# Will this change to a Trainium2 kernel pass its check?

The kernel runs 3 model parts in a row (dcn, ernie, nllbd) on the 8 cores of one Trainium2 chip. It is written with Tile and Bass and kept as a source tree under src/, which a build step joins into one file. The check builds it, runs it in the instruction-level simulator with the race detector on, and compares the outputs with a reference. The source before the change passes.

## The change

~~~diff
--- a/src/dcn/output.py
+++ b/src/dcn/output.py
@@ -18,8 +18,10 @@
         for name in ("yB", "yE"):
             mark = added(k, s, name, banks)
         s.done(mark, k["tmp"], k["bias_sum"], *(k.bank(b) for b in banks))
-def interleave(t):
-    return t.rearrange("t (h p c) -> t h c p", p=128, c=4)
+def in_order(t):
+    return t.rearrange("t (h c p) -> t h p c", c=4, p=128)
+def by_feature(t):
+    return t.rearrange("t (h p c) -> t h p c", p=128, c=4)
 def rows_of_e(k, bank):
     nc, y = k.nc, k["yE"]
     with k.section("rows E", reads=["ident"]) as s:
@@ -28,7 +30,7 @@
             t = nc.tensor.transpose(out[:64, c * 128 : c * 128 + 128], y[:, c, :], k["ident"][:, :])
         turned = s.PE.mark(t)
         s.wait(k.act, turned)
-        copied = s.ACT.mark(nc.scalar.copy(interleave(k["rowsE"][:, :]), out[:64, :512].rearrange("t (h c p) -> t h c p", h=1, c=4)))
+        copied = s.ACT.mark(nc.scalar.copy(by_feature(k["rowsE"][:, :]), in_order(out[:64, :512])))
         s.done(turned, y)
         s.done(copied, bank, k["rowsE"])
 def store_e(k, root):
@@ -45,7 +47,7 @@
                 t = nc.tensor.transpose(out[:n, at : at + 128], y[:, 2 * pair + h, c * n : c * n + n], k["ident"][:, :])
         turned = s.PE.mark(t)
         s.wait(k.act, turned)
-        copied = s.ACT.mark(nc.scalar.copy(interleave(rows[:n, :]), out[:n, :].rearrange("t (h c p) -> t h c p", h=2, c=4)))
+        copied = s.ACT.mark(nc.scalar.copy(by_feature(rows[:n, :]), in_order(out[:n, :])))
         s.done(turned, y)
         s.done(copied, bank, rows)
     first = 256 + wave.first + n * pair
--- a/src/ernie/plan.py
+++ b/src/ernie/plan.py
@@ -42,10 +42,10 @@
             at(12),
             ("sq_yA", "a_qkv", "a_qkv", [128, 8, 256], BF),
             ("rstdA", "a_qkv", "a_qkv", [128, 256], F32),
-            ("csA", "a_qkv", "a_qkv", [128, 2, 256], F32),
+            ("csA", "a_qkv", "a_qkv", [128, 2, 256], BF),
             ("rawA", "a_qkv", "a_qkv", [128, 3, 256], BF),
             ("vTA", "a_qkv", "a_qkv", [128, 256], BF),
-            ("prodA", "a_qkv", "a_qkv", [128, 6, 256], F32),
+            ("prodA", "a_qkv", "a_qkv", [128, 6, 256], BF),
         ),
         (
             at(12),
@@ -78,9 +78,9 @@
         (
             at(8),
             ("rstdB", "a_attn", "a_o", [128, 512], F32),
-            ("csB", "a_attn", "a_o", [128, 2, 512], F32),
+            ("csB", "a_attn", "a_o", [128, 2, 512], BF),
             *((f"rawB{i}", "a_attn", "a_o", [128, 512], BF) for i in range(3)),
-            ("prodB", "a_attn", "a_o", [128, 2, 512], F32),
+            ("prodB", "a_attn", "a_o", [128, 2, 512], BF),
         ),
         (at(8), ("partsB", "a_mlp", "end", [128, 8, 512], BF)),
         (
--- a/src/ernie/tokens.py
+++ b/src/ernie/tokens.py
@@ -1,6 +1,7 @@
 from concourse import mybir
 from src.common import norm
 from src.common.arena import BF
+from src.dcn.output import by_feature, in_order
 ADD, MUL = mybir.AluOpType.add, mybir.AluOpType.mult
 F = mybir.ActivationFunctionType
 def sum_parts(k, w, s, bank):
@@ -46,8 +47,7 @@
             t = nc.tensor.transpose(turned[:n, c * 128 : c * 128 + 128], y1[:, c, :], k["ident"][:, :])
         ready = s.PE.mark(t)
         s.wait(k.act, ready)
-        view = lambda ap, order: ap.rearrange(order, h=2, c=4)
-        copied = s.ACT.mark(nc.scalar.copy(view(out[:, :], "t (h p c) -> t h c p"), view(turned[:n, :], "t (h c p) -> t h c p")))
+        copied = s.ACT.mark(nc.scalar.copy(by_feature(out[:, :]), in_order(turned[:n, :])))
         s.done(ready, y1)
         s.done(copied, bank, out)
 
--- a/src/nllbd/mlp.py
+++ b/src/nllbd/mlp.py
@@ -66,7 +66,7 @@
         s.done(copied, total, turned, y2T, rows)
 def order(k):
     with k.section("y2 order") as s:
-        out = k["y2out"][:, :].rearrange("t (h p c) -> t h c p", h=2, c=4)
-        source = k["root2"][:, :, :].rearrange("t (h c) p -> t h c p", h=2)
+        out = k["y2out"][:, :].rearrange("t (h p c) -> t h p c", h=2, c=4)
+        source = k["root2"][:, :, :].rearrange("t (h c) p -> t h p c", h=2)
         s.done(s.DVE.mark(k.nc.vector.tensor_copy(out, source)), k["y2out"], k["root2"])
 
--- a/src/schedule.py
+++ b/src/schedule.py
@@ -40,30 +40,27 @@
     project.scales(k, A, k.bank(3))
     output.join_rest(k, sums)
     project.wave_a(k, A)
+    project.values(k, A, k.bank(0))
+    attend_a.weights(k, A)
     with exchange.gather(k, k["y_allB"][:, :, :], "b") as send:
         output.add_rest(k, (4, 5))
         send(flat(k["yB"]))
-    root = k.nc.dram_tensor("root0", [8, 64, 512], BF)
-    with exchange.to_root(k, [root[:, :, :]], "r0") as send:
+def ernie(k, stream, beside):
+    with exchange.swap(k, k["partsA"][:, :, :], "a1") as send:
+        attend_a.mix(k, A)
+        share.all_of(k, A, "mix W_o A", "w_o", k["mixA"], (0, 1, 2, 3))
+        send(heads(k["shareA"]))
+    root0 = k.nc.dram_tensor("root0", [8, 64, 512], BF)
+    with exchange.to_root(k, [root0[:, :, :]], "r0") as send:
         output.rows_of_e(k, k.bank(4))
         send([k["rowsE"][:, :]])
-    return root
-def ernie(k, stream, beside):
-    project.values(k, A, k.bank(0))
-    with exchange.swap(k, k["partsA"][:, :, :], "a1") as send:
-        attend_a.weights(k, A)
-        beside("scales p0")
-        attend_a.mix(k, A)
-        beside("p1")
-        share.all_of(k, A, "mix W_o A", "w_o", k["mixA"], (0, 1, 2, 3))
-        send(heads(k["shareA"]))
-    beside("p2 p3 turns fg v m1")
+    beside("p0 scales p1")
     with exchange.gather(k, k["h2_allA"][:, :, :], "a0") as send:
         tokens.out_residual(k, A, k.bank(0))
-        beside("s0")
+        beside("p2")
         tokens.out_norm(k, A, k.bank(1))
         send(flat(k["h2A"]))
-    beside("s1 s2 rA0")
+    beside("fg p3 turns")
     with exchange.swap(k, k["partsA"][:, :, :], "a1") as send:
         for m in range(3):
             both = k.bank(m % 2)
@@ -72,55 +69,55 @@
         k.act.preload_act_table_set(TABLES)
         share.all_of(k, A, "hid W_down A", "w_down", k["hidA"], (0, 1, 0, 1))
         send(heads(k["shareA"]))
-    beside("s3 s4 s5 s6")
+    beside("s0 s1 s2")
     with exchange.gather(k, k["x3_all"][:, :, :], "a0") as send:
         tokens.down_residual(k, A, k.bank(0))
         send(flat(k["odd"]))
-    beside("s7 s8 s9 o0 o1 o2 o3 o4 send_o")
-    root = k.nc.dram_tensor("root1A", [8, 32, 1024], BF)
-    with exchange.to_root(k, [root[:, :, :]], "r1a") as send:
-        tokens.rows(k, A, k.bank(1))
-        send([k["rows1A"][:, :]])
-    return root
-def nllbd(k, beside, root0, root1):
+    beside("v fq s3 s4")
+    return root0
+def nllbd(k, beside, root0):
     mixed, b_v = k["n_mix_all"][:, :, :], k["n_bias"][:, V : V + 1]
-    beside("fq")
     state.start(k)
     state.centred(k, "xn0", 0, gathered=True)
     attend.own(k, (0, 1, 3))
     state.add_bias(k, "xn0", "nllbd_b_o")
     with exchange.gather(k, mixed, "a1") as send:
-        attend.attend(k, "self", k["n_k"], [k["n_v"][:, :]], 96, b_v, (0, 1), True, lambda: beside("x1"))
+        attend.attend(k, "self", k["n_k"], [k["n_v"][:, :]], 96, b_v, (0, 1), True, lambda: None)
         send(k["n_mix"][:, :])
-    beside("h2 send_h2 m2 fc rA1 rA2")
+    beside("s5 s6 m1")
     state.project(k, "xn0", "xn1", "n_o", (0, 1))
     state.centred(k, "xn1", 0)
+    beside("m2 fc")
     attend.cross_query(k, (3, 1))
     state.add_bias(k, "xn1", "nllbd_b_co")
     values = [k["n_cv"][:, i, :] for i in range(3)]
     with exchange.gather(k, mixed, "a0") as send:
-        attend.attend(k, "cross", k["n_ck"], values, 384, k.column["nllbd_b_cv"], (0, 1), False, lambda: beside("g0"))
+        attend.attend(k, "cross", k["n_ck"], values, 384, k.column["nllbd_b_cv"], (0, 1), False, lambda: None)
         send(k["n_mix"][:, :])
-    beside("u0 g1 a0 u1 g2 a1 u2")
-    for _ in exchange.on_root(k):
-        output.store_e(k, root0)
-        k.sp.dma_start(k.outs[1][0:256, :].rearrange("(r t) f -> r t f", r=8), root1[:, :, :])
+    beside("s7 s8 s9 fu")
     state.project(k, "xn1", "xn0", "n_co", (0, 1))
-    beside("a2 fu")
     state.centred(k, "xn0", 0)
     with exchange.swap(k, k["n_parts"][:, :, :], "a1") as send:
         nllbd_mlp.up(k, (0, 3, 1))
         state.add_bias(k, "xn0", "nllbd_b_down")
         nllbd_mlp.share(k, "xn0", (0, 1))
         send(k["n_part"][:, :, :])
-    beside("d0 d1 d2 d3 d4 send_d")
+    beside("o0 o1 o2 o3 o4 send_o")
     root = k["root2"][:, :, :]
     with exchange.gather(k, root, "a0") as send:
         nllbd_mlp.finish(k, (0, 1))
         send(k["y2rows"][:, :])
-    beside("rA3 rB0 rB1")
+    beside("rA0 rA1 rA2 x1 h2 send_h2")
     nllbd_mlp.order(k)
     k.sp.dma_start(k.outs[2][:, :], k["y2out"][:, :])
+    root1 = k.nc.dram_tensor("root1A", [8, 32, 1024], BF)
+    with exchange.to_root(k, [root1[:, :, :]], "r1a") as send:
+        tokens.rows(k, A, k.bank(1))
+        send([k["rows1A"][:, :]])
+    beside("rA3 rB0 g0 u0 g1 a0 u1 g2 a1 u2 a2 d0 d1 d2 d3 d4 send_d rB1 rB2 rB3")
+    for _ in exchange.on_root(k):
+        output.store_e(k, root0)
+        k.sp.dma_start(k.outs[1][0:256, :].rearrange("(r t) f -> r t f", r=8), root1[:, :, :])
     beside("y1")
 def vectors(k):
     with k.section("turn v1", "side", ["ident"]) as s:
@@ -132,11 +129,10 @@
     pieces = {piece: lambda name=name: nllbd_weights.fold(k, name, k.bank(3)) for piece, name in folds.items()}
     pieces["fg"] = lambda: weights.fold(k, ["w_gate", "w_up"], "ernie_g_m")
     return pieces | {"v": lambda: vectors(k), "m1": lambda: memory.turn(k, (4, 5)), "m2": lambda: memory.project(k, (6, 7))}
-def finish(k, beside):
+def finish(k):
     root = k["root1B"][:, :, :]
     with exchange.to_root(k, [root], "r1b", lambda dst, r: dst[:, r, :]) as send:
         send([k["rows1B"][:, :]])
-    beside("rB2 rB3")
     for _ in exchange.on_root(k):
         k.sp.dma_start(k.outs[1][256:768, :].rearrange("(r t) f -> t r f", r=8), root)
 def run(tc, ins, outs):
@@ -147,14 +143,13 @@
         with exchange.gather(k, k["y_allA"][:, :, :], "a0") as send:
             sums = layers.run(k, stream)
             send(flat(k["yA"]))
-        root0 = between(k, stream, sums)
+        between(k, stream, sums)
         pieces = wave_b.pieces(k, stream.rank) | other_pieces(k)
         def beside(names):
             for name in names.split():
                 pieces.pop(name.replace("_", " "))()
-        root1 = ernie(k, stream, beside)
-        nllbd(k, beside, root0, root1)
-        finish(k, beside)
+        nllbd(k, beside, ernie(k, stream, beside))
+        finish(k)
         assert not pieces, pieces
     k.arena.close()
 
~~~

## Review

The diff reorders the pieces handed to beside in src/schedule.py, moves the r0 and r1a root exchanges and halves csA, prodA, csB and prodB to BF. From the schedule hunks: what does the schedule look like before the change?

~~~text
$ cat -n src/schedule.py | sed -n '1,72p'
1	from src.common import columns, consts, exchange
2	from src.common.arena import BF, Arena
3	from src.common.kernel import Kernel
4	from src.common.stream import Stream
5	from src.common.views import flat, heads, own_tokens
6	from src.dcn import layers, load, output
7	from src.dcn import plan as dcn_plan
8	from src.dcn.config import COLUMNS
9	from src.ernie import attend_a, mlp, project, share, tables, tokens, wave_b, weights
10	from src.ernie import plan as ernie_plan
11	from src.ernie.config import A
12	from src.nllbd import attend, memory, state
13	from src.nllbd import mlp as nllbd_mlp
14	from src.nllbd import plan as nllbd_plan
15	from src.nllbd import weights as nllbd_weights
16	from src.nllbd.config import OWN, SHARED, V
17	STAGES = ["start", "dcn", "a_qkv", "a_attn", "a_o", "a_mlp", "a_down", "n_self", "n_cross", "n_mlp", "end"]
18	TOTAL = 207 * 1024
19	TABLES = "natural_log_exp_and_others"
20	NLLB_CHUNKS = {"n_c": ("cq", "ck", "cv"), "n_qkv": ("q", "k", "v")}
21	def open_kernel(tc, ins, outs):
22	    constants, end = consts.plan(203 * 1024, 158 * 1024, "start", "end")
23	    tables = []
24	    for name, wide, rows_at, turned in (("v0", 4, 162, "dcn"), ("v1", 4, 140, "a_down"), ("v2", 1, 141, "a_down")):
25	        table, end = columns.plan(end, name, wide, rows_at * 1024, turned)
26	        tables.append(table)
27	    return Kernel(tc, ins, outs, Arena(tc, [dcn_plan.plan(), ernie_plan.plan(), nllbd_plan.plan(), constants, *tables], STAGES, TOTAL))
28	def stream_on(k, stream):
29	    chunks = lambda *names: [nllbd_weights.loads(k, name, NLLB_CHUNKS.get(name)) for name in names]
30	    stream.issue("ernie", weights.others(k), 2)
31	    with k.section("fetch v1") as s:
32	        columns.fetch(k, s, "v1", SHARED, k.sp)
33	        columns.fetch(k, s, "v2", OWN, k.sp)
34	    memory.fetch(k, k.sp)
35	    stream.issue("nllbd", chunks("n_c", "n_qkv", "n_o", "n_co", "n_up", "n_down"), 1)
36	def between(k, stream, sums):
37	    weights.fold(k, ["w_k", "w_v"], "ernie_g_a")
38	    own_tokens(k, stream.rank, A)
39	    stream_on(k, stream)
40	    project.scales(k, A, k.bank(3))
41	    output.join_rest(k, sums)
42	    project.wave_a(k, A)
43	    with exchange.gather(k, k["y_allB"][:, :, :], "b") as send:
44	        output.add_rest(k, (4, 5))
45	        send(flat(k["yB"]))
46	    root = k.nc.dram_tensor("root0", [8, 64, 512], BF)
47	    with exchange.to_root(k, [root[:, :, :]], "r0") as send:
48	        output.rows_of_e(k, k.bank(4))
49	        send([k["rowsE"][:, :]])
50	    return root
51	def ernie(k, stream, beside):
52	    project.values(k, A, k.bank(0))
53	    with exchange.swap(k, k["partsA"][:, :, :], "a1") as send:
54	        attend_a.weights(k, A)
55	        beside("scales p0")
56	        attend_a.mix(k, A)
57	        beside("p1")
58	        share.all_of(k, A, "mix W_o A", "w_o", k["mixA"], (0, 1, 2, 3))
59	        send(heads(k["shareA"]))
60	    beside("p2 p3 turns fg v m1")
61	    with exchange.gather(k, k["h2_allA"][:, :, :], "a0") as send:
62	        tokens.out_residual(k, A, k.bank(0))
63	        beside("s0")
64	        tokens.out_norm(k, A, k.bank(1))
65	        send(flat(k["h2A"]))
66	    beside("s1 s2 rA0")
67	    with exchange.swap(k, k["partsA"][:, :, :], "a1") as send:
68	        for m in range(3):
69	            both = k.bank(m % 2)
70	            mlp.products(k, A, m, both[:, :256], both[:, 256:])
71	            mlp.activate(k, A, m, both[:, :256], both[:, 256:])
72	        k.act.preload_act_table_set(TABLES)
~~~

Lines 21 to 27 build three column tables; v1 and v2 have rows at 140 and 141 KB and carry a stage a_down, and line 58 to 66 show v and m1 early. The piece table itself lies below line 72. Following the schedule hunk: what does piece v do, and which readers of v1 and v2 run before its new place after the x3_all gather?

~~~text
$ cat -n src/schedule.py | sed -n '73,152p'
73	        share.all_of(k, A, "hid W_down A", "w_down", k["hidA"], (0, 1, 0, 1))
74	        send(heads(k["shareA"]))
75	    beside("s3 s4 s5 s6")
76	    with exchange.gather(k, k["x3_all"][:, :, :], "a0") as send:
77	        tokens.down_residual(k, A, k.bank(0))
78	        send(flat(k["odd"]))
79	    beside("s7 s8 s9 o0 o1 o2 o3 o4 send_o")
80	    root = k.nc.dram_tensor("root1A", [8, 32, 1024], BF)
81	    with exchange.to_root(k, [root[:, :, :]], "r1a") as send:
82	        tokens.rows(k, A, k.bank(1))
83	        send([k["rows1A"][:, :]])
84	    return root
85	def nllbd(k, beside, root0, root1):
86	    mixed, b_v = k["n_mix_all"][:, :, :], k["n_bias"][:, V : V + 1]
87	    beside("fq")
88	    state.start(k)
89	    state.centred(k, "xn0", 0, gathered=True)
90	    attend.own(k, (0, 1, 3))
91	    state.add_bias(k, "xn0", "nllbd_b_o")
92	    with exchange.gather(k, mixed, "a1") as send:
93	        attend.attend(k, "self", k["n_k"], [k["n_v"][:, :]], 96, b_v, (0, 1), True, lambda: beside("x1"))
94	        send(k["n_mix"][:, :])
95	    beside("h2 send_h2 m2 fc rA1 rA2")
96	    state.project(k, "xn0", "xn1", "n_o", (0, 1))
97	    state.centred(k, "xn1", 0)
98	    attend.cross_query(k, (3, 1))
99	    state.add_bias(k, "xn1", "nllbd_b_co")
100	    values = [k["n_cv"][:, i, :] for i in range(3)]
101	    with exchange.gather(k, mixed, "a0") as send:
102	        attend.attend(k, "cross", k["n_ck"], values, 384, k.column["nllbd_b_cv"], (0, 1), False, lambda: beside("g0"))
103	        send(k["n_mix"][:, :])
104	    beside("u0 g1 a0 u1 g2 a1 u2")
105	    for _ in exchange.on_root(k):
106	        output.store_e(k, root0)
107	        k.sp.dma_start(k.outs[1][0:256, :].rearrange("(r t) f -> r t f", r=8), root1[:, :, :])
108	    state.project(k, "xn1", "xn0", "n_co", (0, 1))
109	    beside("a2 fu")
110	    state.centred(k, "xn0", 0)
111	    with exchange.swap(k, k["n_parts"][:, :, :], "a1") as send:
112	        nllbd_mlp.up(k, (0, 3, 1))
113	        state.add_bias(k, "xn0", "nllbd_b_down")
114	        nllbd_mlp.share(k, "xn0", (0, 1))
115	        send(k["n_part"][:, :, :])
116	    beside("d0 d1 d2 d3 d4 send_d")
117	    root = k["root2"][:, :, :]
118	    with exchange.gather(k, root, "a0") as send:
119	        nllbd_mlp.finish(k, (0, 1))
120	        send(k["y2rows"][:, :])
121	    beside("rA3 rB0 rB1")
122	    nllbd_mlp.order(k)
123	    k.sp.dma_start(k.outs[2][:, :], k["y2out"][:, :])
124	    beside("y1")
125	def vectors(k):
126	    with k.section("turn v1", "side", ["ident"]) as s:
127	        columns.turn(k, s, "v1", k.bank(3))
128	        columns.turn(k, s, "v2", k.bank(2))
129	    attend.clear(k)
130	def other_pieces(k):
131	    folds = {"fc": "n_c", "fq": "n_qkv", "fu": "n_up"}
132	    pieces = {piece: lambda name=name: nllbd_weights.fold(k, name, k.bank(3)) for piece, name in folds.items()}
133	    pieces["fg"] = lambda: weights.fold(k, ["w_gate", "w_up"], "ernie_g_m")
134	    return pieces | {"v": lambda: vectors(k), "m1": lambda: memory.turn(k, (4, 5)), "m2": lambda: memory.project(k, (6, 7))}
135	def finish(k, beside):
136	    root = k["root1B"][:, :, :]
137	    with exchange.to_root(k, [root], "r1b", lambda dst, r: dst[:, r, :]) as send:
138	        send([k["rows1B"][:, :]])
139	    beside("rB2 rB3")
140	    for _ in exchange.on_root(k):
141	        k.sp.dma_start(k.outs[1][256:768, :].rearrange("(r t) f -> t r f", r=8), root)
142	def run(tc, ins, outs):
143	    k = open_kernel(tc, ins, outs)
144	    with tc.manual_schedule():
145	        stream = Stream(k)
146	        k.act.preload_act_table_set(TABLES)
147	        with exchange.gather(k, k["y_allA"][:, :, :], "a0") as send:
148	            sums = layers.run(k, stream)
149	            send(flat(k["yA"]))
150	        root0 = between(k, stream, sums)
151	        pieces = wave_b.pieces(k, stream.rank) | other_pieces(k)
152	        def beside(names):
~~~

The import of columns in line 1 and the plan call in line 25 lead to columns.py. Where are the rows and the turned columns of v0, v1 and v2 placed, and until which stage?

~~~text
$ cat -n src/common/columns.py | sed -n '1,60p'
1	from src.common.arena import BF, F32
2	def plan(offset, table, wide, rows_at, turned):
3	    n = 24
4	    tensors = {f"{table}_rows": ("start", turned, rows_at, [n, 128 * wide], BF)}
5	    tensors[f"{table}_cols"] = ("start", "end", offset, [128, n, wide], F32)
6	    tensors[f"{table}_bf"] = ("start", "end", offset + 96 * wide, [128, n, wide], BF)
7	    return tensors, offset + (96 + 64) * wide
8	def fetch(k, s, table, names, queue):
9	    rows, cols, exact, at = k[f"{table}_rows"], k[f"{table}_cols"], k[f"{table}_bf"], 0
10	    width = rows.shape[1]
11	    line = k.line(f"fetch_{table}")
12	    for name in names:
13	        n = k.ins[name].shape[0] // width
14	        mark = line.mark(queue.dma_start(rows[at : at + n, :], k.ins[name].rearrange("(k p) -> k p", p=width)), 16)
15	        k.column[name], k.column_bf[name] = (t[:, at : at + n, :].rearrange("p n c -> p (n c)") for t in (cols, exact))
16	        at += n
17	    k.rows[table] = at
18	    s.done(mark, rows)
19	    return mark
20	def turn(k, s, table, bank):
21	    nc, rows, cols, exact, n = k.nc, k[f"{table}_rows"], k[f"{table}_cols"], k[f"{table}_bf"], k.rows[table]
22	    wide = cols.shape[2]
23	    turned = bank.bitcast(BF)[:, : wide * 32].rearrange("p (c n) -> p n c", c=wide)[:, :n, :]
24	    for c in range(wide):
25	        ready = s.PE.mark(nc.tensor.transpose(turned[:, :, c], rows[:n, c::wide], k["ident"][:n, :n]))
26	    s.wait(k.dve, ready)
27	    nc.vector.tensor_copy(cols[:, :n, :], turned)
28	    copied = s.DVE.mark(nc.vector.tensor_copy(exact[:, :n, :], turned))
29	    s.done(ready, rows)
30	    s.done(copied, cols, exact, bank)
31	    return copied
~~~

columns.py lines 27 and 28 write the cols and bf tiles only in turn, and fetch at line 15 already publishes views of them, so a reader of v1 or v2 before piece v would read unwritten SBUF. Piece v moves to after the x3_all gather. Which names sit in COLUMNS, SHARED and OWN, and which lines of src/ read k.column or k.column_bf?

~~~text
$ grep -rnE 'column\[|column_bf|SHARED|OWN\b|COLUMNS|columns\.|\.column\b|ernie_g_m|bias_of' src
src/ernie/weights.py:18:        done = s.DVE.mark(k.nc.vector.tensor_scalar(w[:, kk, :], w[:, kk, :], k.column[gain][:, kk : kk + 1], None, MUL))
src/nllbd/config.py:5:SHARED = ["nllbd_" + n for n in ("g_a", "b_a", "b_o", "g_c", "b_c", "b_co", "g_m", "b_m", "b_down")]
src/nllbd/config.py:6:OWN = ["nllbd_" + n for n in ("b_q", "b_k", "b_v", "b_cq", "b_ck", "b_cv", "b_up")]
src/nllbd/config.py:7:SPEC = {n: (ALL,) for n in OWN}
src/nllbd/state.py:29:    nc, t, b = k.nc, k[x], k.column[bias]
src/nllbd/memory.py:36:        s.done(s.ACT.mark(nc.scalar.activation(k["n_ck"][:, :], keys[:, :MEM], IDENTITY, bias=k.column["nllbd_b_ck"][:, 0:1])), keys, k["n_ck"])
src/nllbd/weights.py:27:                b = k.column_bf["nllbd_b_" + norm][:, kk : kk + 1]
src/nllbd/weights.py:33:            added = s.DVE.mark(nc.vector.tensor_tensor(out[:, column : column + 1], bank[:, i : i + 1], k.column["nllbd_" + bias][:, j : j + 1], ADD))
src/nllbd/weights.py:35:            g = k.column["nllbd_g_" + norm][:, kk : kk + 1]
src/schedule.py:8:from src.dcn.config import COLUMNS
src/schedule.py:16:from src.nllbd.config import OWN, SHARED, V
src/schedule.py:25:        table, end = columns.plan(end, name, wide, rows_at * 1024, turned)
src/schedule.py:32:        columns.fetch(k, s, "v1", SHARED, k.sp)
src/schedule.py:33:        columns.fetch(k, s, "v2", OWN, k.sp)
src/schedule.py:102:        attend.attend(k, "cross", k["n_ck"], values, 384, k.column["nllbd_b_cv"], (0, 1), False, lambda: beside("g0"))
src/schedule.py:127:        columns.turn(k, s, "v1", k.bank(3))
src/schedule.py:128:        columns.turn(k, s, "v2", k.bank(2))
src/schedule.py:133:    pieces["fg"] = lambda: weights.fold(k, ["w_gate", "w_up"], "ernie_g_m")
src/dcn/layers.py:3:from src.dcn.config import COLUMNS
src/dcn/layers.py:10:    vectors = columns.fetch(k, s, "v0", [f"dcn_{n}" for n in COLUMNS] + ["ernie_g_a", "ernie_g_m"], k.act)
src/dcn/layers.py:22:    turned = columns.turn(k, s, "v0", f.claim(0))
src/dcn/layers.py:27:    f.ready["half_g"] = [s.DVE.mark(k.nc.vector.tensor_scalar(k["half_g"][:, :], k.column["dcn_g_n"][:, :], 0.5, None, norm.MUL))]
src/dcn/layers.py:31:    bias = k.column["dcn_b_d2"]
src/dcn/layers.py:59:        x0, b_d1 = cross.acts_of(f, 0), k.column["dcn_b_d1"]
src/dcn/norm.py:30:    x, g = k["tmp"][:, :, ts], k.column["dcn_g_n"][:, :].unsqueeze(2).broadcast_to([128, 4, ts.stop - ts.start])
src/dcn/cross.py:32:    b, x0 = k.column[f"dcn_b_c{layer}"], k["x0_own"]
src/dcn/cross.py:56:        b, x0, tmp = k.column["dcn_b_c2"], k["x0_own"], k["tmp"]
src/dcn/config.py:4:COLUMNS = ["b_c0", "b_c1", "b_c2", "g_n", "b_n", "b_d1", "b_d2", "b_d3"]
src/dcn/config.py:5:SPEC = {f"dcn_{n}": ("hbm",) if n[0] in "bg" else (None, "hbm") for n in COLUMNS + ["w_c0", "w_c1", "w_c2", "w_d1", "w_d2", "w_d3"]}
src/dcn/plain.py:6:    v = p.vec = p.table(["dcn_g_n", "ernie_g_a", "ernie_g_m"])
src/dcn/load.py:58:    both = [k.column[n][:, :] for n in ("dcn_b_n", "dcn_b_d3")]
src/common/columns.py:15:        k.column[name], k.column_bf[name] = (t[:, at : at + n, :].rearrange("p n c -> p (n c)") for t in (cols, exact))
src/common/kernel.py:7:        self.every_line, self.line_sets, self.column, self.column_bf, self.rows = [], {}, {}, {}, {}
~~~

The second hazard is the new order of the pieces against each other, from the diff hunk on ernie and nllbd. How does wave_b.pieces bind each piece name such as p0, s0 and x1 to functions and banks?

~~~text
$ grep -rnE . src/ernie/wave_b.py
1:from src.common import exchange
2:from src.common.views import flat, heads, own_tokens
3:from src.dcn import output
4:from src.ernie import attend_b, mlp, project, share, tokens
5:from src.ernie.config import A, B
6:def projections(k, rank):
7:    def scales():
8:        own_tokens(k, rank, B)
9:        project.scales(k, B, k.bank(3))
10:    def chunk(c):
11:        if c < 4:
12:            project.chunk_product(k, B, c, k.bank(4 + c))
13:        if 0 < c < 4:
14:            project.chunk_swap(k, B, c - 1, k.bank(3 + c))
15:        if c > 1:
16:            project.chunk_turn(k, B, c - 2, k.bank(2 + c))
17:    def last():
18:        project.chunk_turn(k, B, 3, k.bank(7))
19:        chunk(4)
20:        project.values(k, B, k.bank(3))
21:    return {"scales": scales, "turns": last} | {f"p{c}": lambda c=c: chunk(c) for c in range(4)}
22:def attention(k):
23:    return {f"s{n}": lambda n=n: attend_b.piece(k, B, n) for n in range(attend_b.PIECES)}
24:def shared(k, prefix, name, weight, act):
25:    banks = lambda i: (4, 5) if i % 2 == 0 else (6, 7)
26:    def product(i):
27:        if i < 4:
28:            share.products(k, B, name, weight, k[act], (2 * i, 2 * i + 1), banks(i))
29:        if i:
30:            share.evacuate(k, B, (2 * i - 2, 2 * i - 1), banks(i - 1))
31:    def send():
32:        with exchange.swap(k, k["partsB"][:, :, :], "b") as send:
33:            send(heads(k["shareB"]))
34:    return {f"{prefix}{i}": lambda i=i: product(i) for i in range(5)} | {f"send {prefix}": send}
35:def residual(k):
36:    def send():
37:        with exchange.gather(k, k["h2_allB"][:, :, :], "b") as send:
38:            send(flat(k["h2B"]))
39:    return {"x1": lambda: tokens.out_residual(k, B, k.bank(2)), "h2": lambda: tokens.out_norm(k, B, k.bank(2)), "send h2": send}
40:def feed_forward(k):
(56 lines in all)
~~~

Readers of SHARED and OWN columns are state.py 29, memory.py 36, weights.py 27 to 35 and schedule.py 102 with nllbd names, and v0 serves ernie gains. wave_b.py line 23 binds s0 to s9 to attend_b.piece. The new order puts v, fq and nllbd work on banks 0 to 3 and m1 on banks 4 and 5 between those pieces. Which banks and marks does attend_b.py carry from one piece to the next?

~~~text
$ cat -n src/ernie/attend_b.py | sed -n '1,80p'
1	from src.common import softmax
2	from src.common.arena import BF
3	STEPS = [(h, i) for h in range(2) for i in range(2, 6)]
4	PIECES = len(STEPS) + 2
5	def scores(k, w, s, n):
6	    nc = k.nc
7	    h, i = STEPS[n]
8	    keys, bank = (i + 1) * 128, k.arena.pair(4 if n % 2 == 0 else 6)
9	    q, first = k["qB"][:, h, (i - 2) * 128 : (i - 1) * 128], min(keys, 512)
10	    nc.tensor.matmul(bank[:, :256], lhsT=q, rhs=k["kA"][:, :], start=True, stop=False)
11	    nc.tensor.matmul(bank[:, 256:first], lhsT=q, rhs=k["kB"][:, : first - 256], start=False, stop=keys > 512)
12	    if keys > 512:
13	        nc.tensor.matmul(bank[:, 512:keys], lhsT=q, rhs=k["kB"][:, 256 : keys - 256], start=True, stop=False)
14	    mark = s.PE.mark(nc.tensor.matmul(bank[:, keys - 128 : keys], lhsT=k["ident"][:, :], rhs=k["causal"][:, :], start=False, stop=True))
15	    s.done(mark, k["qB"], k["kA"], k["kB"])
16	    return bank, keys, mark
17	def mix(k, w, s, n):
18	    h, i = STEPS[n]
19	    for j in range(i + 1):
20	        value = k["vA"][:, j, :] if j < 2 else k["vB"][:, j - 2, :]
21	        mm = k.nc.tensor.matmul(k.bank(2)[:, (i - 2) * 128 : (i - 1) * 128], lhsT=value, rhs=k[f"pTB{n % 2}"][:, j * 128 : j * 128 + 128], start=j == 0, stop=j == i)
22	    mark = s.PE.mark(mm)
23	    s.done(mark, k[f"pTB{n % 2}"], k["vA"], k["vB"], k.bank(2))
24	    return h, i, mark
25	def piece(k, w, n):
26	    nc, reads = k.nc, ["ident"] + ["causal"] * (n < 8)
27	    with k.section(f"attend B{n}", w.chain, reads if n < 9 else []) as s:
28	        if n < 8:
29	            bank, keys, scored = scores(k, w, s, n)
30	        if 0 < n < 9:
31	            last = n - 1
32	            blocks, p, pT, total = STEPS[last][1] + 1, k[f"pB{last % 2}"], k[f"pTB{last % 2}"], k[f"statB{last % 2}"][:, 1:2]
33	            inverse = softmax.inverse(k, s, total)
34	            s.wait(k.dve, inverse)
35	            weighed = softmax.weigh(k, s, p[:, : blocks * 128], total)
36	            s.wait(k.pe, weighed)
37	            turned = k.bank(3).bitcast(BF)
38	            for j in range(blocks):
39	                t = nc.tensor.transpose(turned[:, j * 128 : j * 128 + 128], p[:, j * 128 : j * 128 + 128], k["ident"][:, :])
40	            ready = s.PE.mark(t)
41	            s.done(ready, p)
42	            s.done(weighed, k[f"statB{last % 2}"])
43	        if n > 1:
44	            h, i, mixed = mix(k, w, s, n - 2)
45	        if n < 8:
46	            p, stat = k[f"pB{n % 2}"], k[f"statB{n % 2}"]
47	            s.wait(k.dve, scored)
48	            found = softmax.peak(k, s, bank[:, :keys], stat[:, 0:1])
49	        if 0 < n < 9:
50	            engine, line, copy = (k.act, s.ACT, nc.scalar.copy) if n % 2 else (k.dve, s.DVE, nc.vector.tensor_copy)
51	            s.wait(engine, ready)
52	            copied = line.mark(copy(pT[:, : blocks * 128], turned[:, : blocks * 128]))
53	            s.done(copied, k.bank(3), pT)
54	        if n < 8:
55	            s.wait(k.act, found)
56	            summed = softmax.exps(k, s, bank[:, :keys], p[:, :keys], stat[:, 0:1], stat[:, 1:2])
57	            s.done(summed, bank, p, stat)
58	        if n > 1 and i == 5:
59	            s.wait(k.act, mixed)
60	            s.done(s.ACT.mark(nc.scalar.copy(k["mixB"][:, h, :], k.bank(2))), k["mixB"], k.bank(2))
~~~

The bindings of s0 to s9 and of the pieces that shared makes on banks 4 to 7 came from wave_b.py lines 22 to 34. The new order of nllbd depends on memory: m1 is memory.turn on banks 4 and 5, m2 memory.project on 6 and 7, from schedule.py line 134. Which tiles does memory.py read and write, and what must m2 follow?

~~~text
$ cat -n src/nllbd/memory.py | sed -n '1,60p'
1	from concourse import mybir
2	from src.common.arena import BF
3	from src.common.layout import chunk_columns
4	from src.nllbd.config import MEM
5	IDENTITY = mybir.ActivationFunctionType.Identity
6	def fetch(k, queue):
7	    line = k.line("fetch_memory")
8	    with k.section("fetch memory", "side") as s:
9	        mark = line.mark(queue.dma_start(k["mem_rows"][:, :, :], k.ins["nllbd_mem"].rearrange("(i p) f -> p i f", p=128)), 16)
10	        s.done(mark, k["mem_rows"])
11	def turn(k, banks):
12	    nc, rows, memT = k.nc, k["mem_rows"], k["memT"]
13	    with k.section("memory turn", "side", ["ident"]) as s:
14	        for i in range(3):
15	            bank = k.bank(banks[i % 2])
16	            out = bank.bitcast(BF)
17	            if i == 2:
18	                s.wait(k.pe, copied[0])
19	            for c in range(8):
20	                t = nc.tensor.transpose(out[:, c * 128 : c * 128 + 128], rows[:, i, chunk_columns(c)], k["ident"][:, :])
21	            ready = s.PE.mark(t)
22	            engine, line, copy = (k.act, s.ACT, nc.scalar.copy) if i % 2 else (k.dve, s.DVE, nc.vector.tensor_copy)
23	            s.wait(engine, ready)
24	            mark = line.mark(copy(memT[:, :, i * 128 : i * 128 + 128], out.rearrange("p (c t) -> p c t", c=8)))
25	            copied = [mark] if i == 0 else copied
26	            s.done(mark, bank, memT)
27	        s.done(ready, rows)
28	def project(k, banks):
29	    nc, w, memT = k.nc, k["n_c"], k["memT"]
30	    with k.section("memory keys and values", "side", ["v2_cols"]) as s:
31	        keys, values = k.bank(banks[0]), k.bank(banks[1])
32	        for kk in range(8):
33	            mm = nc.tensor.matmul(keys[:, :MEM], lhsT=w[:, 1, kk, :], rhs=memT[:, kk, :], start=kk == 0, stop=kk == 7)
34	        ready = s.PE.mark(mm)
35	        s.wait(k.act, ready)
36	        s.done(s.ACT.mark(nc.scalar.activation(k["n_ck"][:, :], keys[:, :MEM], IDENTITY, bias=k.column["nllbd_b_ck"][:, 0:1])), keys, k["n_ck"])
37	        for i in range(3):
38	            for kk in range(8):
39	                mm = nc.tensor.matmul(values[:, i * 128 : i * 128 + 128], lhsT=memT[:, kk, i * 128 : i * 128 + 128], rhs=w[:, 2, kk, :], start=kk == 0, stop=kk == 7)
40	        ready = s.PE.mark(mm)
41	        s.wait(k.act, ready)
42	        s.done(s.ACT.mark(nc.scalar.copy(k["n_cv"][:, :, :].rearrange("p i e -> p (i e)"), values[:, :384])), values, k["n_cv"])
43	        s.done(ready, w, memT)
~~~

attend_b.py line 21 accumulates each head in bank 2 over four pieces: STEPS gives i=2 to 5, so for head 0 mix runs in s2 to s5 and line 60 copies the bank out in s5; columns.turn puts v2 into bank 2, and v now runs between s2 and s3. Following k.bank in both: is the bank one fixed tile, and what orders or refuses a foreign writer?

~~~text
$ cat -n src/common/arena.py | sed -n '1,80p'
1	from math import prod
2	from concourse import mybir
3	BF, F32 = mybir.dt.bfloat16, mybir.dt.float32
4	KB = 1024
5	SIZE = {BF: 2, F32: 4}
6	class Arena:
7	    def __init__(self, tc, plans, stages, total):
8	        self.nc, self.stage = tc.nc, {s: i for i, s in enumerate(stages)}
9	        self.base = -(-self.nc.sbuf_base // 32) * 32
10	        self.guard = self.nc.sbuf_tensor("arena", [128, total], mybir.dt.uint8)
11	        self.guard.__enter__()
12	        self.plan, self.placed, self.total = {}, {}, total
13	        for plan in plans:
14	            for name, entry in plan.items():
15	                assert name not in self.plan, name
16	                self.plan[name] = entry
17	        self.check()
18	        self.banks = {}
19	    def span(self, name):
20	        first, last, offset, shape, dtype = self.plan[name]
21	        return self.stage[first], self.stage[last], offset, offset + prod(shape[1:]) * SIZE[dtype]
22	    def check(self):
23	        spans = sorted(((self.span(n), n) for n in self.plan), key=lambda x: x[0][2])
24	        for i, ((a0, a1, lo, hi), name) in enumerate(spans):
25	            assert lo % 32 == 0 and hi <= self.total, (name, lo, hi)
26	            for (b0, b1, low, _), other in spans[i + 1 :]:
27	                if low >= hi:
28	                    break
29	                assert a1 < b0 or b1 < a0, f"{name} and {other} share bytes from {low} in stages {max(a0, b0)}..{min(a1, b1)}"
30	    def __getitem__(self, name):
31	        if name not in self.placed:
32	            _, _, offset, shape, dtype = self.plan[name]
33	            self.placed[name] = self.nc.alloc_sbuf_tensor_at(name, shape, dtype, offset=self.base + offset)
34	        return self.placed[name]
35	    def pair(self, i):
36	        if not self.banks:
37	            for name in (0, 1, 2, 3, 4, 6):
38	                self.banks[name] = self.nc.alloc_psum_tensor(f"bank{name}", [128, 512 if name < 4 else 1024], F32)
39	        return self.banks[i][:, :]
40	    def bank(self, i):
41	        at = 512 * (i % 2)
42	        return self.pair(i) if i < 4 else self.pair(i - i % 2)[:, at : at + 512]
43	    def close(self):
44	        self.guard.__exit__(None, None, None)
45	def follow(offset, *entries):
46	    plan = {}
47	    for name, first, last, shape, dtype in entries:
48	        plan[name] = (first, last, offset, shape, dtype)
49	        offset += -(-prod(shape[1:]) * SIZE[dtype] // 32) * 32
50	    return plan, offset
51	def blocks(*all_blocks):
52	    plan = {}
53	    for offset, *entries in all_blocks:
54	        plan |= follow(offset, *entries)[0]
55	    return plan
~~~

Other open hazards are tile slots of wave B that outlive their stages in the new order, semaphores of the exchanges, and the BF tiles. Following k.section and k.bank from attend_b.py lines 22 to 27: what does kernel.py pass a section and a bank to?

~~~text
$ cat -n src/common/kernel.py | sed -n '1,80p'
1	from src.common.order import ENGINES, Line, Section
2	class Kernel:
3	    def __init__(self, tc, ins, outs, arena):
4	        self.tc, self.nc, self.ins, self.outs, self.arena = tc, tc.nc, ins, outs, arena
5	        nc = tc.nc
6	        self.pe, self.act, self.dve, self.pool, self.sp = nc.tensor, nc.scalar, nc.vector, nc.gpsimd, nc.sync
7	        self.every_line, self.line_sets, self.column, self.column_bf, self.rows = [], {}, {}, {}, {}
8	    def line(self, name):
9	        self.every_line.append(Line(self.tc, name))
10	        return self.every_line[-1]
11	    def section(self, name, chain="main", reads=()):
12	        if chain not in self.line_sets:
13	            self.line_sets[chain] = {e: self.line(f"{chain}_{e}") for e in ENGINES}
14	        return Section(self, name, self.line_sets[chain], reads)
15	    def bank(self, i):
16	        return self.arena.bank(i)
17	    def __getitem__(self, name):
18	        return self.arena[name]
~~~

From the plan hunk of the diff, wave B tiles carry stage names such as a_attn and a_o, whereas s5 to s9, the o pieces, x1 and h2 now run inside or after nllbd. Which weight and wave A tiles does the plan place, and until which stage does each one live?

~~~text
$ cat -n src/ernie/plan.py | sed -n '1,80p'
1	from src.common.arena import BF, F32, KB, blocks
2	W, B_WORK, A_WORK, KEEP = 64 * KB, 94 * KB, 142 * KB, 175 * KB
3	def weights():
4	    return blocks(
5	        (
6	            W,
7	            ("w_q", "dcn", "a_attn", [128, 8, 256], BF),
8	            ("w_k", "dcn", "a_attn", [128, 8, 128], BF),
9	            ("w_v", "dcn", "a_attn", [128, 8, 128], BF),
10	            ("w_o", "dcn", "n_self", [128, 2, 1024], BF),
11	            ("w_gate", "dcn", "n_cross", [128, 8, 384], BF),
12	            ("w_up", "dcn", "n_cross", [128, 8, 384], BF),
13	            ("w_down", "dcn", "n_mlp", [128, 3, 1024], BF),
14	        ),
15	        (
16	            KEEP,
17	            ("tab", "dcn", "a_o", [128, 2, 768], BF),
18	            ("y_allA", "start", "n_cross", [128, 8, 256], BF),
19	            ("y_allB", "dcn", "end", [128, 8, 512], BF),
20	        ),
21	        (A_WORK, ("turn_rows", "start", "dcn", [128, 2, 6, 64], BF), ("turn_dup", "start", "dcn", [128, 2, 6, 64, 2], BF)),
22	        (198 * KB, *((f"rows0_{i}", "a_o", "end", [128, 1024], BF) for i in range(2))),
23	        (
24	            0,
25	            ("root1B", "end", "end", [64, 8, 1024], BF),
26	        ),
27	    )
28	def wave_a():
29	    at = lambda kb: A_WORK + int(kb * KB)
30	    return blocks(
31	        (
32	            at(0),
33	            ("kA", "a_qkv", "n_self", [128, 256], BF),
34	            ("vA", "a_qkv", "n_self", [128, 2, 128], BF),
35	            ("qA", "a_qkv", "a_attn", [128, 2, 256], BF),
36	            ("x0A", "a_qkv", "a_o", [128, 8, 32], BF),
37	            ("x1A", "a_o", "a_down", [128, 8, 32], F32),
38	            ("partsA", "a_qkv", "a_down", [128, 8, 256], BF),
39	            ("h2_allA", "a_attn", "a_mlp", [128, 8, 256], BF),
40	        ),
41	        (
42	            at(12),
43	            ("sq_yA", "a_qkv", "a_qkv", [128, 8, 256], BF),
44	            ("rstdA", "a_qkv", "a_qkv", [128, 256], F32),
45	            ("csA", "a_qkv", "a_qkv", [128, 2, 256], F32),
46	            ("rawA", "a_qkv", "a_qkv", [128, 3, 256], BF),
47	            ("vTA", "a_qkv", "a_qkv", [128, 256], BF),
48	            ("prodA", "a_qkv", "a_qkv", [128, 6, 256], F32),
49	        ),
50	        (
51	            at(12),
52	            ("pA", "a_attn", "a_attn", [128, 768], BF),
53	            ("pTA", "a_attn", "a_attn", [128, 768], BF),
54	            ("statA", "a_attn", "a_attn", [128, 2, 4], F32),
55	            ("mixA", "a_attn", "a_o", [128, 2, 256], BF),
56	        ),
57	        (
58	            at(17),
59	            ("shareA", "a_o", "a_down", [128, 8, 8, 32], BF),
60	            ("sqA", "a_o", "a_o", [128, 8, 32], BF),
61	            ("rA", "a_o", "a_o", [128, 32], F32),
62	            ("h2A", "a_o", "a_mlp", [128, 8, 32], BF),
63	            *((f"{n}A{i}", "a_mlp", "a_mlp", [128, 256], F32) for n in ("th", "g") for i in range(2)),
64	            ("hidA", "a_mlp", "a_down", [128, 3, 256], BF),
65	        ),
66	        (
67	            at(30),
68	            ("y1A", "a_down", "n_self", [128, 8, 32], BF),
69	            ("odd", "a_down", "n_self", [128, 8, 16], BF),
70	            ("rows1A", "a_down", "end", [32, 1024], BF),
71	        ),
72	    )
73	def wave_b():
74	    at = lambda kb: B_WORK + int(kb * KB)
75	    return blocks(
76	        (at(0), ("sq_yB", "a_attn", "a_attn", [128, 8, 512], BF)),
77	        (at(0), ("shareB", "n_self", "end", [128, 8, 8, 64], BF)),
78	        (
79	            at(8),
80	            ("rstdB", "a_attn", "a_o", [128, 512], F32),
~~~

arena.py lines 35 to 42 allocate banks 0 to 3 as one PSUM tensor each and banks 4 and 5, like 6 and 7, as the halves of one, and stages are checked only statically in lines 22 to 29, so neither refuses a foreign writer of bank 2. kernel.py line 14 passes sections to src/common/order.py. Following Section and s.done: does anything refuse a bank that is in use?

~~~text
$ cat -n src/common/order.py | sed -n '1,80p'
1	ENGINES = ("pe", "act", "dve", "pool", "sp")
2	class Line:
3	    def __init__(self, tc, name):
4	        self.name, self.sem, self.count = name, tc.alloc_semaphore(name), 0
5	    def mark(self, inst, by=1):
6	        inst.then_inc(self.sem, by)
7	        self.count += by
8	        return self, self.count
9	class Section:
10	    def __init__(self, k, name, lines, reads):
11	        self.k, self.name, self.lines, self.reads = k, name, lines, reads
12	        self.listed, self.waited = {}, {}
13	        for engine in ENGINES:
14	            setattr(self, engine.upper(), lines[engine])
15	    def __enter__(self):
16	        assert not any(line.count for line in self.k.every_line), "sections do not nest"
17	        self.critical = self.k.tc.tile_critical(name=self.name, done=self.listed)
18	        self.critical.__enter__()
19	        return self
20	    def wait(self, engine, mark):
21	        line, value = mark
22	        if self.waited.get((id(engine), line.name), 0) < value:
23	            self.waited[id(engine), line.name] = value
24	            engine.wait_ge(line.sem, value)
25	    def done(self, mark, *tensors):
26	        line, value = mark
27	        whole = [getattr(t, "tensor", t).ap() for t in tensors]
28	        self.listed.setdefault((line.sem, value), []).extend(whole)
29	    def __exit__(self, *failure):
30	        for line in self.k.every_line:
31	            if line.count:
32	                self.listed.setdefault((line.sem, line.count), []).extend((self.k[t] if isinstance(t, str) else t).ap() for t in self.reads)
33	                line.count = 0
34	        return self.critical.__exit__(*failure)
~~~

A tile that moves past its stage is the other hazard: w_o ends at n_self and w_gate at n_cross in ernie/plan.py lines 10 to 12, while the o and g pieces now run in or after the nllbd feed-forward. Which plan entries of src/ begin at n_self, n_cross, n_mlp or end and could lie on those bytes?

~~~text
$ grep -rnE '"(a_down|n_self|n_cross|n_mlp|end)", "(a_down|n_self|n_cross|n_mlp|end)"|KB,$|at\([0-9.]+\)|KB = |, [A-Z_]+ = [0-9]+ \* KB' src
src/ernie/plan.py:2:W, B_WORK, A_WORK, KEEP = 64 * KB, 94 * KB, 142 * KB, 175 * KB
src/ernie/plan.py:25:            ("root1B", "end", "end", [64, 8, 1024], BF),
src/ernie/plan.py:32:            at(0),
src/ernie/plan.py:42:            at(12),
src/ernie/plan.py:51:            at(12),
src/ernie/plan.py:58:            at(17),
src/ernie/plan.py:67:            at(30),
src/ernie/plan.py:68:            ("y1A", "a_down", "n_self", [128, 8, 32], BF),
src/ernie/plan.py:69:            ("odd", "a_down", "n_self", [128, 8, 16], BF),
src/ernie/plan.py:70:            ("rows1A", "a_down", "end", [32, 1024], BF),
src/ernie/plan.py:76:        (at(0), ("sq_yB", "a_attn", "a_attn", [128, 8, 512], BF)),
src/ernie/plan.py:77:        (at(0), ("shareB", "n_self", "end", [128, 8, 8, 64], BF)),
src/ernie/plan.py:79:            at(8),
src/ernie/plan.py:85:        (at(8), ("partsB", "a_mlp", "end", [128, 8, 512], BF)),
src/ernie/plan.py:87:            at(21),
src/ernie/plan.py:98:            at(36),
src/ernie/plan.py:99:            ("h2_allB", "n_self", "n_mlp", [128, 8, 512], BF),
src/ernie/plan.py:100:            ("x1B", "n_self", "end", [128, 8, 64], F32),
src/ernie/plan.py:101:            ("sqB", "n_self", "n_cross", [128, 8, 64], BF),
src/ernie/plan.py:102:            ("rB", "n_self", "n_cross", [128, 64], F32),
src/ernie/plan.py:105:            at(21),
src/ernie/plan.py:106:            ("h2B", "n_cross", "n_cross", [128, 8, 64], BF),
src/ernie/plan.py:108:        (at(27), *((f"{n}B{i}", "n_cross", "n_mlp", [128, 512], F32) for n in ("th", "g") for i in range(2))),
src/ernie/plan.py:109:        (at(22), ("hidB", "n_cross", "end", [128, 3, 512], BF)),
src/ernie/plan.py:110:        (at(16), ("y1B", "n_mlp", "end", [128, 8, 64], BF), ("rows1B", "n_mlp", "end", [64, 1024], BF)),
src/nllbd/plan.py:15:            190 * KB,
src/nllbd/plan.py:20:            196 * KB,
src/nllbd/plan.py:27:            155 * KB,
src/nllbd/plan.py:28:            ("xn0", "n_self", "n_mlp", STATE, F32),
src/nllbd/plan.py:29:            ("xn1", "n_self", "n_mlp", STATE, F32),
src/nllbd/plan.py:30:            ("n_cent", "n_self", "n_mlp", STATE, BF),
src/nllbd/plan.py:31:            ("n_t", "n_self", "n_mlp", [128, 4, 96], F32),
src/nllbd/plan.py:32:            ("n_vT", "n_self", "n_self", [128, 96], BF),
src/nllbd/plan.py:33:            ("n_xb", "n_self", "n_mlp", STATE, BF),
src/nllbd/plan.py:34:            ("n_sq", "n_self", "n_mlp", STATE, BF),
src/nllbd/plan.py:37:            60 * KB,
src/nllbd/plan.py:38:            ("x3_all", "a_down", "n_self", [128, 8, 128], BF),
src/nllbd/plan.py:39:            ("n_mix_all", "n_self", "n_cross", [128, 8, 96], BF),
src/nllbd/plan.py:43:            ("n_p", "n_self", "n_cross", [96, 2, 384], BF),
src/nllbd/plan.py:44:            ("n_pT", "n_self", "n_cross", [128, 6, 96], BF),
(55 lines in all)
~~~

order.py lines 25 to 34 list tensors under each mark, in the dict that line 17 hands to tile_critical; those lines refuse no foreign writer of bank 2 between two sections. The plan grep gave no entry from n_self on in the 64 KB weight region, but 15 of 55 lines were not printed, so that reuse stays open. Does the check report wrong values from the overwritten columns of bank 2?

## Verdict

1. The change moves piece v from before s0 to between s2 and s3 (old schedule.py lines 60, 63; new "s0 s1 s2", then "v fq s3 s4").
2. attend_b.py lines 18 to 24: mix writes bank 2 columns (i-2)*128 onward for steps n-2, so head 0 fills the bank in s2, s3, s4 and s5. Lines 58 to 60 copy it to mixB in s5, when i is 5.
3. v calls columns.turn for v2 in bank 2 (schedule.py line 128). columns.py lines 23 to 25 transpose v2 rows, wide 1, into its first bfloat16 columns. These are bytes s2 has just written for i=2, and s3 to s5 write from column 128 on, so nothing restores them.
4. Before, v ended before s2. arena.py lines 36 to 42 make bank 2 one fixed tensor, and order.py lines 25 to 34 list its users and refuse none. The sections are likely ordered, so no race is expected; mixB takes bias bits for the first tokens of head 0, finite but wrong.
5. Column readers: fc, fq, m2 and state.add_bias still follow v. Bank 3 is released inside each s piece that uses it, s1 to s8 (line 53), scores in line 57. v1_rows is turned before x1 reaches its bytes.
6. Open: w_gate and w_o past their stages, the moved root exchanges, and the BF tiles csA, prodA, csB, prodB; they weigh less than the certain overwrite.

Forecast: wrong values.

## The check

~~~text
tile_stack_dcn_ernie_nllbd.py: 41 modules, 1929 lines
Relative error of output 0 in the simulator: 2.633e-03
Relative error of output 1 in the simulator: 3.943e-02
Relative error of output 2 in the simulator: 5.528e-03
E   AssertionError: relative error 3.942763e-02 > 2e-2 in output 1
E   assert 0.039427628733787044 < 0.02
1 failed
~~~

## Finding the cause

The check names output 1 with relative error 3.943e-02 against a limit of 2e-2, so the kernel ran to its end with wrong values, and outputs 0 and 2 are within the limit. Piece v also calls attend.clear. Which tile does attend.clear write?

~~~text
$ grep -rnE 'def clear|memset|n_kz|n_bd|zero|"n_p"|"n_pT"|"n_bias"|KB,$' src/nllbd
src/nllbd/mlp.py:10:    nc, w, h, hid, bias = k.nc, k["n_up"], k["n_cent"], k["n_hid"], k["n_bias"]
src/nllbd/plan.py:15:            190 * KB,
src/nllbd/plan.py:20:            196 * KB,
src/nllbd/plan.py:23:            ("n_bias", "a_qkv", "n_mlp", [128, 8], F32),
src/nllbd/plan.py:27:            155 * KB,
src/nllbd/plan.py:37:            60 * KB,
src/nllbd/plan.py:43:            ("n_p", "n_self", "n_cross", [96, 2, 384], BF),
src/nllbd/plan.py:44:            ("n_pT", "n_self", "n_cross", [128, 6, 96], BF),
src/nllbd/plan.py:52:            144 * KB,
src/nllbd/weights.py:22:    nc, w, out = k.nc, k[name], k["n_bias"]
src/nllbd/attend.py:9:def clear(k):
src/nllbd/attend.py:11:        s.done(s.POOL.mark(k.nc.gpsimd.memset(k["n_q"][:, :, :], 0.0)), k["n_q"])
src/nllbd/attend.py:18:        bias = k["n_bias"][rows, column : column + 1]
src/nllbd/attend.py:39:        keys = s.ACT.mark(nc.scalar.activation(k["n_k"][:, :], out[:, 1, :], IDENTITY, bias=k["n_bias"][:, K : K + 1]))
src/nllbd/attend.py:49:        s.done(keys, k["n_k"], k["n_bias"], k["n_t"])
src/nllbd/attend.py:50:        s.done(turned, k["n_q"], k["n_bias"], k["n_t"])
src/nllbd/attend.py:63:        s.done(turned, k["n_q"], k["n_bias"], k["n_t"], k["n_r"])
src/nllbd/attend.py:65:    nc, q, p, pT, stat, mix = k.nc, k["n_q"], k["n_p"], k["n_pT"], k["n_stat"], k["n_mix"]
~~~

The plan hunk of the diff rounds csB and prodB to BF, which could add to the error of output 1. From ernie/plan.py line 80 on: which tiles of wave B lie where, and does any of them share bytes with the v1 and v2 rows at 140 and 141 KB?

~~~text
$ cat -n src/ernie/plan.py | sed -n '73,116p'
73	def wave_b():
74	    at = lambda kb: B_WORK + int(kb * KB)
75	    return blocks(
76	        (at(0), ("sq_yB", "a_attn", "a_attn", [128, 8, 512], BF)),
77	        (at(0), ("shareB", "n_self", "end", [128, 8, 8, 64], BF)),
78	        (
79	            at(8),
80	            ("rstdB", "a_attn", "a_o", [128, 512], F32),
81	            ("csB", "a_attn", "a_o", [128, 2, 512], BF),
82	            *((f"rawB{i}", "a_attn", "a_o", [128, 512], BF) for i in range(3)),
83	            ("prodB", "a_attn", "a_o", [128, 2, 512], BF),
84	        ),
85	        (at(8), ("partsB", "a_mlp", "end", [128, 8, 512], BF)),
86	        (
87	            at(21),
88	            ("qB", "a_attn", "n_self", [128, 2, 512], BF),
89	            ("kB", "a_attn", "n_self", [128, 512], BF),
90	            ("vTB", "a_attn", "a_o", [128, 512], BF),
91	            ("vB", "a_attn", "n_self", [128, 4, 128], BF),
92	            ("x0B", "a_attn", "n_cross", [128, 8, 64], BF),
93	            *((f"{n}B{i}", "a_o", "n_self", [128, 768], BF) for n in ("p", "pT") for i in range(2)),
94	            *((f"statB{i}", "a_o", "n_self", [128, 2], F32) for i in range(2)),
95	            ("mixB", "a_o", "n_self", [128, 2, 512], BF),
96	        ),
97	        (
98	            at(36),
99	            ("h2_allB", "n_self", "n_mlp", [128, 8, 512], BF),
100	            ("x1B", "n_self", "end", [128, 8, 64], F32),
101	            ("sqB", "n_self", "n_cross", [128, 8, 64], BF),
102	            ("rB", "n_self", "n_cross", [128, 64], F32),
103	        ),
104	        (
105	            at(21),
106	            ("h2B", "n_cross", "n_cross", [128, 8, 64], BF),
107	        ),
108	        (at(27), *((f"{n}B{i}", "n_cross", "n_mlp", [128, 512], F32) for n in ("th", "g") for i in range(2))),
109	        (at(22), ("hidB", "n_cross", "end", [128, 3, 512], BF)),
110	        (at(16), ("y1B", "n_mlp", "end", [128, 8, 64], BF), ("rows1B", "n_mlp", "end", [64, 1024], BF)),
111	    )
112	def plan():
113	    return weights() | wave_a() | wave_b()
~~~

The trace rests on the other users of bank 2 being absent from s2 to s5 apart from piece v, between which the schedule runs state.start, attend.own and the self attention. Which lines of src/ pass bank 2 to a section?

~~~text
$ grep -rnE 'bank\(2|\.pair\(|claim\(|for b in|banks = ' src
src/ernie/attend_a.py:39:        turned = k.bank(2).bitcast(BF)
src/ernie/attend_a.py:56:        s.done(copied, k.bank(2))
src/ernie/project.py:48:        for b in range(2):
src/ernie/project.py:58:        nc.tensor.matmul(k.bank(2)[:, :], lhsT=k["turn"][:, :], rhs=flat(raw, 0, 2), start=True, stop=True)
src/ernie/project.py:67:        out = k.bank(2).rearrange("p (j t) -> p j t", j=2)
src/ernie/project.py:78:        s.done(crossed_q, k.bank(2), k.bank(3), cs)
src/ernie/wave_b.py:16:            project.chunk_turn(k, B, c - 2, k.bank(2 + c))
src/ernie/wave_b.py:25:    banks = lambda i: (4, 5) if i % 2 == 0 else (6, 7)
src/ernie/wave_b.py:39:    return {"x1": lambda: tokens.out_residual(k, B, k.bank(2)), "h2": lambda: tokens.out_norm(k, B, k.bank(2)), "send h2": send}
src/ernie/wave_b.py:41:    banks = lambda m: (k.bank(4), k.bank(5)) if m % 2 == 0 else (k.bank(6), k.bank(7))
src/ernie/wave_b.py:52:    tokens.down_residual(k, B, k.bank(2))
src/ernie/wave_b.py:53:    tokens.rows(k, B, k.bank(2))
src/ernie/share.py:29:        for b in range(4):
src/ernie/attend_b.py:8:    keys, bank = (i + 1) * 128, k.arena.pair(4 if n % 2 == 0 else 6)
src/ernie/attend_b.py:21:        mm = k.nc.tensor.matmul(k.bank(2)[:, (i - 2) * 128 : (i - 1) * 128], lhsT=value, rhs=k[f"pTB{n % 2}"][:, j * 128 : j * 128 + 128], start=j == 0, stop=j == i)
src/ernie/attend_b.py:23:    s.done(mark, k[f"pTB{n % 2}"], k["vA"], k["vB"], k.bank(2))
src/ernie/attend_b.py:60:            s.done(s.ACT.mark(nc.scalar.copy(k["mixB"][:, h, :], k.bank(2))), k["mixB"], k.bank(2))
src/nllbd/attend.py:29:    first, second, third = (k.bank(b) for b in banks)
src/schedule.py:125:        columns.turn(k, s, "v2", k.bank(2))
src/dcn/layers.py:22:    turned = columns.turn(k, s, "v0", f.claim(0))
src/dcn/layers.py:62:        f.free[6], f.free[7] = tables.turn(k, s, f.ready["tables"], (f.claim(6), f.claim(7)))
src/dcn/layers.py:78:        s.done(ended, *(k.bank(b) for b in range(8)), *(k[n] for n in rest))
src/dcn/norm.py:9:    out = f.claim(bank)[:, : ts.stop - ts.start]
src/dcn/norm.py:22:    out = f.claim(bank)[:, : ts.stop - ts.start]
src/dcn/cross.py:8:    out = [f.claim(banks[c // 2])[:, (c % 2) * 256 : (c % 2) * 256 + 256] for c in range(4)]
src/dcn/output.py:20:        s.done(mark, k["tmp"], k["bias_sum"], *(k.bank(b) for b in banks))
src/dcn/flow.py:12:    def claim(self, bank):
src/dcn/deep.py:7:    out = (f.claim(bank) if c % 2 == 0 else k.bank(bank))[:, c % 2 * 256 : c % 2 * 256 + 256]
src/dcn/load.py:42:        rows, out = k[f"xrows{tile}"], f.claim(6 + tile).bitcast(BF)
src/common/arena.py:18:        self.banks = {}
src/common/arena.py:42:        return self.pair(i) if i < 4 else self.pair(i - i % 2)[:, at : at + 512]
~~~

The size of the overwrite depends on how many rows v2 has, since columns.py lines 23 to 25 write, for wide 1, one bfloat16 column per row of the table. Which bias names does OWN hold in src/nllbd/config.py?

~~~text
$ grep -rnE . src/nllbd/config.py
1:N = 96
2:MEM = 384
3:EPS = "eps5"
4:ALL = ("core_a", "core_b", "hbm")
5:SHARED = ["nllbd_" + n for n in ("g_a", "b_a", "b_o", "g_c", "b_c", "b_co", "g_m", "b_m", "b_down")]
6:OWN = ["nllbd_" + n for n in ("b_q", "b_k", "b_v", "b_cq", "b_ck", "b_cv", "b_up")]
7:SPEC = {n: (ALL,) for n in OWN}
8:SPEC |= {"nllbd_w_" + n: (None, ALL) for n in ("q", "k", "v", "cq", "ck", "cv", "up")}
9:SPEC |= {"nllbd_w_down": (ALL, None)}
10:Q, K, V, CQ, UP = 0, 1, 2, 3, 4
~~~

The bank grep showed attend_b.py lines 21 to 60, ernie projection, x1 and h2 pieces, wave_b lines 52 and 53 and schedule.py line 125 on bank 2; config.py shows seven OWN names, not their lengths. The s pieces carry bank 2 across v, whereas bank 1 is in no lines of attend_b.py. Does turning v2 through bank 1 bring output 1 under 2e-2?

The check names output 1, relative error 3.94e-02 above 2e-2. The mix of wave B accumulates head 0 in bank 2: attend_b.py line 21 writes columns 0 to 127 in s2 and the later blocks in s3 to s5, and line 60 copies the bank to mixB in s5. The changed schedule runs "s0 s1 s2", then "v fq s3 s4". Piece v transposes v2_rows into bank 2 (columns.py line 25, called from vectors), so bias bits replace the first columns that s2 wrote, and s3 to s5 start at column 128 and never restore them. The lines of order.py refuse no such use of the bank, and no message came before the comparison of the outputs. The line that set it off is beside("v fq s3 s4") in src/schedule.py, which took v from its place before s0.

~~~diff
--- a/src/schedule.py
+++ b/src/schedule.py
@@ -122,7 +122,7 @@
 def vectors(k):
     with k.section("turn v1", "side", ["ident"]) as s:
         columns.turn(k, s, "v1", k.bank(3))
-        columns.turn(k, s, "v2", k.bank(2))
+        columns.turn(k, s, "v2", k.bank(1))
     attend.clear(k)
 def other_pieces(k):
     folds = {"fc": "n_c", "fq": "n_qkv", "fu": "n_up"}
~~~

The kernel likely passes: bank 2 keeps the columns of s2 until the copy in s5, and bank 1 holds nothing across v, so output 1 should fall below 2e-2 and the order of pieces stays as the change set it. The BF rounding of csB and prodB likely stays small.

~~~text
tile_stack_dcn_ernie_nllbd.py: 41 modules, 1929 lines
Relative error of output 0 in the simulator: 2.633e-03
Relative error of output 1 in the simulator: 4.375e-03
Relative error of output 2 in the simulator: 5.528e-03
1 passed
~~~

## Why

In src/ernie/attend_b.py, mix collects head 0 of wave B in bank 2: piece s2 writes columns 0 to 127, s3 to s5 the later blocks, and s5 copies the bank to mixB. The change runs piece v between s2 and s3, and vectors in src/schedule.py turned v2 through bank 2, so columns.turn wrote the transposed v2_rows over the first columns that s2 had filled, and s3 to s5 write from column 128 on. Output 1 came out at 3.943e-02 against the limit of 2e-2. With v2 turned through bank 1 and nothing else changed, it came out at 4.375e-03 and the check passed. In these runs, turning v2 through bank 2 between s2 and s3 failed, while bank 1 between s2 and s3 held.

Read before the verdict: src/schedule.py:1-72, src/schedule.py:73-152, src/common/columns.py:1-60, src/ernie/attend_b.py:1-80, src/nllbd/memory.py:1-60, src/common/arena.py:1-80, src/common/kernel.py:1-80, src/ernie/plan.py:1-80, src/common/order.py:1-80.
